# Will this change to a Trainium2 kernel pass its check?

The kernel runs 3 model parts in a row (pythia, phi, minicpm) on the 8 cores of one Trainium2 chip. It is written with Tile and Bass and kept as a source tree under src/, which a build step joins into one file. The check builds it, runs it in the instruction-level simulator with the race detector on, and compares the outputs with a reference. The source before the change passes.

## The change

~~~diff
--- a/src/common/exchange.py
+++ b/src/common/exchange.py
@@ -44,6 +44,11 @@
     def gather(self, flow, there, here, word, **sizes):
         self._broadcast(flow, there, here, repeat=word, sizes=sizes)
     def arrive(self, flow, *buffers):
+        if getattr(self, "diag", False):
+            for _ in range(7):
+                self.cc.wait_inc(flow.slot, 2, block_collective=True)
+            self.cc.wait_inc(flow.slot, flow.broadcast - 14, acquire=list(buffers), block_collective=True)
+            return
         self.cc.wait_inc(flow.slot, flow.broadcast, acquire=list(buffers))
     def reader(self, inst):
         return free_of(self.tc, inst, self.triggers, "the arrivals cover the data")
--- a/src/minicpm/config.py
+++ b/src/minicpm/config.py
@@ -21,7 +21,7 @@
 SCALE = 0.102062073
 Q = Chunks.every(10, KD)
 GATE_UP = Chunks(*((t, t + 3) for t in range(0, 18, 3)), (18, KD))
-GATED = 2
+GATED = 1
 DOWN = Chunks((0, 1), (1, 2), (2, 4), (4, 5))
 DOWN_EARLY = 3
 ROW_GC = 0
--- a/src/minicpm/front.py
+++ b/src/minicpm/front.py
@@ -65,6 +65,7 @@
 def send_new_latent(k):
     _to_sequences(k, k.kvrecv, k.kvsend)
 def send_queries(k):
+    k.xch.diag = True
     _to_sequences(k, k.qrecv, k.qsend)
 def second_cache(k):
     k.stream.run("minicpm_second_cache", loads.second_cache(k), row=SHORT)
--- a/src/phi/down.py
+++ b/src/phi/down.py
@@ -37,6 +37,8 @@
 def send_first(k):
     first = k.heir.x.shape[0]
     for tokens in (slice(0, first), slice(first, P)):
+        k.xch.diag = False
         scatter_partial(k, 0, tokens)
+    k.xch.diag = True
     k.xch.settle_broadcasts()
 
--- a/src/phi/out.py
+++ b/src/phi/out.py
@@ -22,6 +22,7 @@
 def sum0(k):
     pair_sum(k, k.rows_of[0].mine, k.recv[0][:], k.two[:], k.total[:, 0, :], letter="p")
 def send(k):
+    k.xch.diag = False
     scatter_partial(k, 1)
 def root0(k):
     to_root(k, 0)
~~~

## Review

The diff alters the arrival wait in src/common/exchange.py, the constant GATED in src/minicpm/config.py, and a diag flag set in three files. Where in src/ are arrive, diag, GATED and settle_broadcasts defined and used?

~~~text
$ grep -rnE '\.arrive\(|diag|GATED|settle_broadcasts|def arrive' src
src/pythia/down.py:68:        k.xch.settle_broadcasts()
src/common/partials.py:6:    k.xch.arrive(flow, recv[tokens])
src/common/exchange.py:46:    def arrive(self, flow, *buffers):
src/common/exchange.py:101:    def settle_broadcasts(self):
src/common/exchange.py:118:    k.xch.arrive(flow, there)
src/common/exchange.py:123:    k.xch.arrive(flow, whole)
src/common/exchange.py:126:    k.xch.arrive(flow, x)
src/phi/down.py:41:    k.xch.settle_broadcasts()
src/minicpm/config.py:24:GATED = 2
src/minicpm/plan.py:4:    B, BL, C, DOWN, DOWN_EARLY, FL, GATE_UP, GATED, H, HE, HL, HQ, KT_F, KV, NB, NL, Q, QW, REM, ROT, ROW, ROW_END, ST,
src/minicpm/plan.py:17:        "wg", lambda n: [P, 2, n, FL], lambda load: f"{'gate' if load < GATED else 'keys'} ffn",
src/minicpm/loads.py:4:    C, DOWN, DOWN_EARLY, FL, GATE_UP, GATED, KT_F, Q, QW, ROW_COS, ROW_GC, ROW_SIN,
src/minicpm/loads.py:32:    return gate_up(k, range(GATED))
src/minicpm/loads.py:34:    return gate_up(k, range(GATED, len(GATE_UP) - 1))
~~~

The grep listed three users of arrive in src/common/exchange.py, one in src/common/partials.py, and GATED in plan.py line 17 and loads.py lines 32 and 34. What does the exchange do with flow.slot, flow.broadcast and acquire?

~~~text
$ cat -n src/common/exchange.py | sed -n '1,80p'
1	from contextlib import contextmanager
2	from concourse import bass
3	from src.common.base import BF16, CORES, D, ENG, GROUPS, P
4	from src.common.order import free_of
5	from src.common.routes import arms
6	class Flow:
7	    def __init__(self, slot):
8	        self.slot = slot
9	        self.broadcast = 0
10	        self.pieces = 0
11	class Exchange:
12	    def __init__(self, tc, arena):
13	        self.tc, self.nc, self.arena, self.cc, self.ranks, self.triggers = tc, tc.nc, arena, None, {}, []
14	    def open(self, shared, flows, counted=1, own_barrier=False):
15	        self.collective = self.tc.collective(
16	            replica_groups=GROUPS, shared_outs=shared, sems=flows + counted, alternate_barrier_sems=own_barrier
17	        )
18	        self.cc = self.collective.__enter__()
19	        self.slots = list(self.cc.sems)
20	        self.spare = [self.slots.pop() for _ in range(counted)]
21	        self.sent = self.spare.pop() if counted else None
22	        self.triggers, self.sources, self.told, self.counted = [], [], 0, 0
23	    def close(self):
24	        assert not self.slots, "flows of the block that nothing uses"
25	        for view in self.sources:
26	            self.arena.check_view(view)
27	        self.collective.__exit__(None, None, None)
28	    @contextmanager
29	    def block(self, shared, flows, **kind):
30	        self.open(shared, flows, **kind)
31	        yield self
32	        self.close()
33	    def flow(self):
34	        return Flow(self.slots.pop(0))
35	    def _broadcast(self, flow, there, here, **word):
36	        flow.broadcast += self.cc.remote_dma_broadcast_einops(
37	            there, here, remote_sem=flow.slot, local_sem=self.sent, **word
38	        )
39	        self.triggers.append(self.cc.last_trigger)
40	        self.sources.append(here)
41	        self.counted += 1
42	    def scatter(self, flow, there, here, word, **sizes):
43	        self._broadcast(flow, there, here, rearrange=word, sizes=sizes)
44	    def gather(self, flow, there, here, word, **sizes):
45	        self._broadcast(flow, there, here, repeat=word, sizes=sizes)
46	    def arrive(self, flow, *buffers):
47	        self.cc.wait_inc(flow.slot, flow.broadcast, acquire=list(buffers))
48	    def reader(self, inst):
49	        return free_of(self.tc, inst, self.triggers, "the arrivals cover the data")
50	    def _send(self, flow, there, here, arm, target, counted=True):
51	        self.cc.remote_dma(
52	            there, here, remote_sem=flow.slot, local_sem=self.sent if counted else None, pid=arm.chip[target].pnc,
53	            routing_id=arm.chip[target].rid, dma_engine_mask=arm.mask(arm.rank, target),
54	        )
55	    def swap(self, flow, there, here, shared):
56	        for arm in arms(self.tc, ENG.Pool):
57	            other = arm.rank ^ 1
58	            self._send(flow, there(arm.rank), here(arm.rank), arm, other)
59	            self.cc.wait_inc(flow.slot, arm.engines(other, arm.rank), acquire=[shared])
60	    def give(self, flow, there, here, gives):
61	        for arm in arms(self.tc, ENG.Pool):
62	            other = arm.rank ^ 1
63	            if gives(arm.rank):
64	                self._send(flow, there, here, arm, other, counted=False)
65	            else:
66	                self.cc.wait_inc(flow.slot, arm.engines(other, arm.rank), acquire=[there])
67	    def to_root(self, sends, arrived=(), last=False):
68	        self.sources += [here for _, pieces in sends for _, here in pieces(0)]
69	        for arm in arms(self.tc, ENG.Pool):
70	            for flow, pieces in sends if arm.rank else ():
71	                for there, here in pieces(arm.rank):
72	                    self._send(flow, there, here, arm, 0)
73	            if arm.rank == 0:
74	                for flow, buffers in arrived:
75	                    pieces = flow.pieces + sum(len(to(0)) for of, to in sends if of is flow)
76	                    self.cc.wait_inc(flow.slot, pieces * arm.arrivals(), acquire=buffers)
77	            if last:
78	                told = self.told + sum(len(to(0)) for _, to in sends)
79	                self._settle(told * arm.engines(arm.rank, 0) if arm.rank else 0)
80	        for flow, pieces in sends:
~~~

The grep put settle_broadcasts at line 101 and the callers of arrive at lines 118, 123 and 126 of src/common/exchange.py. Which flows do those callers wait on, and what does settle_broadcasts wait for?

~~~text
$ cat -n src/common/exchange.py | sed -n '81,140p'
81	            flow.pieces += len(pieces(0))
82	            self.told += len(pieces(0))
83	    def all_to_root(self, flow, pieces, masks, arrived):
84	        self.sources += [here for _, here in pieces(0)]
85	        union = 0
86	        for mask in masks:
87	            union |= mask
88	        for arm in arms(self.tc, ENG.Pool):
89	            root = arm.chip[0]
90	            transfers = [
91	                bass.RemoteDMATransfer(
92	                    dma_engine_mask=mask, srcs=[bass.Src(here)],
93	                    dsts=[bass.Dst(there, rid=root.rid, pnc=root.pnc, write_sem=flow.slot.sem)],
94	                )
95	                for mask, (there, here) in zip(masks, pieces(arm.rank))
96	            ]
97	            self.cc.remote_dma_fused(transfers, local_sem=self.sent)
98	            if arm.rank == 0:
99	                self.cc.wait_inc(flow.slot, CORES * sum(mask.bit_count() for mask in masks), acquire=[arrived])
100	            self._settle((self.told * arm.engines(arm.rank, 0) if arm.rank else 0) + union.bit_count())
101	    def settle_broadcasts(self):
102	        assert not self.told
103	        count = self.counted * self.nc.gpsimd.remote_dma_broadcast_local_sem_inc
104	        self.cc.wait_inc(self.sent, count, acquire_for_writing=self.sources)
105	        self.sent, self.sources, self.counted = self.spare.pop(), [], 0
106	    def _settle(self, told):
107	        count = self.counted * self.nc.gpsimd.remote_dma_broadcast_local_sem_inc + told
108	        self.cc.wait_inc(self.sent, count, acquire_for_writing=self.sources, block_collective=True)
109	    def rank(self, queue):
110	        if queue not in self.ranks:
111	            self.ranks[queue] = queue.partition_id()
112	        return self.ranks[queue]
113	    def store(self, queue, out, here, row=None):
114	        return queue.dma_start(out=out, in_=here, cond=self.rank(queue) == 0, max_dma_last_dim=row)
115	def all_to_all(k, there, here, word, **sizes):
116	    flow = k.xch.flow()
117	    k.xch.scatter(flow, there, here, word, **sizes)
118	    k.xch.arrive(flow, there)
119	def all_gather(k, whole, parts, word):
120	    flow = k.xch.flow()
121	    for there, here in parts:
122	        k.xch.gather(flow, there, here, word)
123	    k.xch.arrive(flow, whole)
124	def hand_on(k, flow, x, mine):
125	    k.xch.gather(flow, x.rearrange("p (r f) -> p r f", r=CORES), mine, "R p f -> S p R f")
126	    k.xch.arrive(flow, x)
127	class Rows:
128	    def __init__(self, whole):
129	        self.whole = whole
130	        self.slots = whole.rearrange("p (r f) -> p r f", r=CORES)
131	    def store(self, xch, queue, out):
132	        return xch.store(queue, out, self.whole, row=2048)
133	class GatheredRows(Rows):
134	    def __init__(self, k, tiles, n):
135	        super().__init__(k.nc.dram_tensor(f"{k.NAME}_rows{n}", [P, D], BF16)[:, :])
136	        self.tiles, self.n = tiles, n
137	    @property
138	    def mine(self):
139	        return self.tiles[self.n][:]
140	    def pieces(self, a, b):
~~~

Exchange.arrive at lines 46 and 47 makes one wait_inc for flow.broadcast; the callers wait on their own new flow or one handed in. Whether 7 waits of 2 and one of flow.broadcast - 14 add up depends on wait_inc. Where is it defined, with block_collective and remote_dma_broadcast_local_sem_inc?

~~~text
$ grep -rnE 'def wait_inc|block_collective|remote_dma_broadcast_local_sem_inc|remote_dma_broadcast_remote_sem_inc|def remote_dma_broadcast' lib/concourse
(library or docs, not printed)
~~~

The grep pointed to lib/concourse/tile.py, where the collective's wait_inc stands at line 727 and its handling of block_collective runs to line 806. How does it count increments, and which duties and limits does a wait with block_collective=True carry?

~~~text
$ cat -n lib/concourse/tile.py | sed -n '727,806p'
(library or docs, not printed)
~~~

wait_inc in tile.py adds inc to the slot's announced total and, when blocking, executes on Pool and holds later sends of the collective. A partial wait of 2 may be met by different senders. The diff sets the flag on k.xch and nothing resets it but src/phi/out.py and src/phi/down.py, so the order of the models matters. In which order does src/main.py run the parts that use k.xch?

~~~text
$ cat -n src/main.py | sed -n '1,80p'
1	from src.common.program import run, shards_of
2	from src.minicpm.layer import MiniCPM
3	from src.phi.layer import Phi
4	from src.pythia.layer import Pythia
5	LAYERS = (Pythia, Phi, MiniCPM)
6	TIMELINE = (
7	    "pythia.head",
8	    "pythia.two",
9	    "pythia.up",
10	    "pythia.rest phi.fetch",
11	    "phi.hand pythia.down",
12	    "phi.stats0 pythia.second",
13	    "pythia.third phi.turn0 phi.stats1",
14	    "phi.totals pythia.fifth",
15	    "phi.turn1 phi.qkv0 pythia.sixth minicpm.meet",
16	    "phi.qkv1 pythia.end",
17	    "phi.up minicpm.early phi.open phi.up_more",
18	    "minicpm.fetch minicpm.hand phi.down0",
19	    "minicpm.more pythia.store_last minicpm.ready phi.out0 phi.sum0 phi.down1",
20	    "minicpm.gate phi.send minicpm.squares minicpm.start minicpm.rms minicpm.project",
21	    "minicpm.keys phi.root0",
22	    "minicpm.att0",
23	    "minicpm.att1",
24	    "minicpm.att2",
25	    "minicpm.values phi.store0 minicpm.mix phi.end minicpm.x2 phi.store1",
26	    "minicpm.ffn phi.closed",
27	)
28	def input_shard_spec():
29	    return shards_of(LAYERS)
30	def tile_stack_pythia_phi_minicpm_b_kernel(tc, ins, outs):
31	    run(tc, LAYERS, TIMELINE, ins, outs)
~~~

src/main.py orders phi.down0, phi.out0, phi.down1, phi.send, then minicpm.start and minicpm.keys. Which arrive of Phi falls between the flag's True and its False in src/phi/down.py and src/phi/out.py?

~~~text
$ cat -n src/phi/out.py | sed -n '1,60p'
1	from src.common.base import P
2	from src.common.exchange import hand_on
3	from src.common.reduce import pair_sum, pe_sum, split_sum
4	from src.phi.config import NL, TT
5	from src.phi.down import down_section, scatter_partial
6	def to_root(k, tt):
7	    rows = k.rows_of[tt]
8	    rows.keep(k.pool)
9	    k.xch.to_root([(k.root[tt], rows.pieces(0, NL))], [(k.root[tt], [rows.whole])])
10	def store(k, tt):
11	    k.rows_of[tt].store(k.xch, k.sp, k.out[tt * P : (tt + 1) * P, :])
12	def out0(k):
13	    k.xch.rank(k.act)
14	    k.act.preload_act_table_set("natural_log_exp_and_others")
15	    k.root = [k.xch.flow() for _ in range(TT)]
16	    xs = k.heir.xs[:]
17	    n = xs.shape[0]
18	    split_sum(k, xs, k.recv[0][0:n], k.two[0:n], k.total[0:n, 0, :])
19	    hand_on(k, k.xch.flow(), k.heir.x[:], xs)
20	def down1(k):
21	    down_section(k, 1)
22	def sum0(k):
23	    pair_sum(k, k.rows_of[0].mine, k.recv[0][:], k.two[:], k.total[:, 0, :], letter="p")
24	def send(k):
25	    scatter_partial(k, 1)
26	def root0(k):
27	    to_root(k, 0)
28	def end(k):
29	    acc = k.heir.banks[k.bank_number("last_sum")][:, 0:NL]
30	    pe_sum(k, acc, k.recv[1][:], group=False, start=True)
31	    k.add("v", k.rows_of[1].mine, acc, k.total[:, 1, :])
32	    to_root(k, 1)
~~~

Phi's hand_on at src/phi/out.py line 19 and MiniCPM's send_queries appear to run under the flag. The partial count of 2 stays the first hazard. The second hazard is GATED, which src/minicpm/loads.py uses at lines 32 and 34. Which loads does GATED move?

~~~text
$ cat -n src/minicpm/loads.py | sed -n '1,60p'
1	from src.common.base import D, P
2	from src.common.stream import load, one_each, row
3	from src.minicpm.config import (
4	    C, DOWN, DOWN_EARLY, FL, GATE_UP, GATED, KT_F, Q, QW, ROW_COS, ROW_GC, ROW_SIN,
5	)
6	def small(k):
7	    rows = [
8	        (k.rows[:, ROW_COS : ROW_COS + 16], k.ins["cos"][:, :]),
9	        (k.rows[:, ROW_SIN : ROW_SIN + 16], k.ins["sin"][:, :]),
10	        (k.rows[:, ROW_GC : ROW_GC + C], row(k.ins["g_c"][:])),
11	    ]
12	    columns = lambda name: k.ins[name][:].rearrange("(p t) -> p t", p=P)
13	    w_uk = load(k.wuk, (k.wuk[:], k.ins["w_uk"].rearrange("(p k) h e -> p k (h e)", p=P)))
14	    w_kv = load(k.wkv, (k.wkv[:], k.ins["w_kv"].rearrange("(p t) n -> p t n", p=P)))
15	    gains = one_each([k.gat, k.gmt], lambda n: columns(("g_a", "g_m")[n]))
16	    return [*gains, load(k.rows, *rows), w_uk, w_kv]
17	def long_rows(k, name, width, a, b, rows=slice(None)):
18	    return k.ins[name][rows, :].rearrange("(p t) n -> p (t n)", p=P)[:, a * width : b * width]
19	def w_q(k):
20	    return Q.loads(k.wq, lambda t, a, b: [(t[:], long_rows(k, "w_q", QW, a, b))])
21	def latents(k, i):
22	    source = k.ins["lat_past"].rearrange("b (p t) c -> b p (t c)", p=P)[i]
23	    return load(k.lat[i], (k.lat[i][:].rearrange("p t c -> p (t c)"), source))
24	def rope_keys(k, pair):
25	    source = k.ins["rot_past"][2 * pair : 2 * pair + 2].rearrange("b (p t) r -> (b p) (t r)", t=32)
26	    return load(k.rot[pair], (k.rot[pair][:].rearrange("p t r -> p (t r)"), source))
27	def gate_up(k, which):
28	    flat = lambda tile, j: tile[:, j].rearrange("p t n -> p (t n)")
29	    pieces = lambda t, a, b: [(flat(t, j), long_rows(k, name, FL, a, b)) for j, name in enumerate(("w_gate", "w_up"))]
30	    return GATE_UP.loads(k.wg, pieces, which)
31	def first_gates(k):
32	    return gate_up(k, range(GATED))
33	def other_gates(k):
34	    return gate_up(k, range(GATED, len(GATE_UP) - 1))
35	def w_down(k, which):
36	    pieces = lambda t, a, b: [(t[:].rearrange("p t n -> p (t n)"), long_rows(k, "w_down", D, a, b, slice(0, KT_F * P)))]
37	    return DOWN.loads(k.wd, pieces, which)
38	def early_cache(k):
39	    return [latents(k, 1), latents(k, 2)]
40	def first_cache(k):
41	    return [latents(k, 0), rope_keys(k, 0), rope_keys(k, 1)]
42	def second_cache(k):
43	    w_uv = load(k.wuv, (k.wuv[:], k.ins["w_uv"].rearrange("(p k) h e -> p k h e", p=P)))
44	    return [w_uv, *w_o(k), latents(k, 3)]
45	def w_o(k):
46	    rows = k.ins["w_o"].rearrange("(j q c) n -> q j (c n)", j=4, c=5)
47	    return [load(k.wo, *((k.wo[:, j].rearrange("p c n -> p (c n)"), rows[:, j]) for j in range(4)))]
48	def down_early(k):
49	    return w_down(k, range(DOWN_EARLY))
50	def down_begin(k):
51	    rest = load(k.wdr, (k.wdr[:], k.ins["w_down"][KT_F * P :, :]))
52	    tiles = k.ins["w_down"][0 : KT_F * P, :].rearrange("(p t) n -> p t n", p=P)
53	    last = one_each(k.wdl, lambda n: tiles[:, KT_F - 1, D // 2 * n : D // 2 * n + D // 2])
54	    return [*gate_up(k, [len(GATE_UP) - 1]), rest, *w_down(k, range(DOWN_EARLY, len(DOWN))), *last]
~~~

The first grep showed src/minicpm/plan.py line 17 giving wg tiles the life "gate ffn" below GATED and "keys ffn" from it on. Which tiles share or free their memory between gate and keys?

~~~text
$ cat -n src/minicpm/plan.py | sed -n '1,80p'
1	from src.common.arena import held
2	from src.common.base import CORES, D, F32, KD, P
3	from src.minicpm.config import (
4	    B, BL, C, DOWN, DOWN_EARLY, FL, GATE_UP, GATED, H, HE, HL, HQ, KT_F, KV, NB, NL, Q, QW, REM, ROT, ROW, ROW_END, ST,
5	)
6	GATE_UP_FOLLOWS = {n: f"phi.wdown{n}" for n in range(5)} | {5: "phi.wo0"}
7	LATENTS = (("fetch", "phi.wup0"), ("early", "phi.wqkv1"), ("early", "phi.wqkv2"), ("fetch", None))
8	TILES = {
9	    **Q.tiles("wq", lambda n: [P, n * QW], "hand project", follows=("phi.wup1", "phi.wup2").__getitem__),
10	    "wkv": held([P, KD, KV], "meet project"),
11	    "wuk": held([P, 2, HL * HE], "meet ready"),
12	    **{f"lat{i}": held([P, ST, C], f"{life} att2", follows=freed) for i, (life, freed) in enumerate(LATENTS)},
13	    **{f"rot{n}": held([P, 32, ROT], "fetch keys") for n in range(2)},
14	    "wuv": held([P, 2, H, HE], "more mix", follows="phi.wup3"),
15	    "wo": held([P, 4, 5, NL], "more mix", follows="phi.wup4"),
16	    **GATE_UP.tiles(
17	        "wg", lambda n: [P, 2, n, FL], lambda load: f"{'gate' if load < GATED else 'keys'} ffn",
18	        follows=GATE_UP_FOLLOWS.get,
19	    ),
20	    **DOWN.tiles("wd", lambda n: [P, n, D], lambda load: f"{'att2' if load < DOWN_EARLY else 'values'} ffn"),
21	    **{f"wdl{n}": held([P, D // 2], "values ffn") for n in range(2)},
22	    "wdr": held([REM, D], "values ffn"),
23	    "rows": held([1, ROW_END], "meet ready"),
24	    "gat": held([P, KD], "meet start"),
25	    "gmt": held([P, KD], "meet ffn"),
26	    "s4": held([P, B], "ready ffn"),
27	    "ranks": held([B, CORES], "ready keys", F32),
28	    "sel4": held([B, BL], "ready"),
29	    "sel": held([B, BL, 64], "ready att0"),
30	    "idp": held([P, 2, H], "ready att2"),
31	    "gcb": held([P, C], "ready att0"),
32	    "cm": held([B, KV], "ready keys", F32),
33	    "sm": held([B, ROT], "ready keys", F32),
34	    "rope": held([P, ROT], "ready project"),
35	    "cs": held([P, 2], "ready", F32),
36	    "nsin": held([P, 1], "ready", F32),
37	    "m7": held([B, 2], "ready", F32),
38	    "inbox": held([P, D + CORES * NB], "meet ffn"),
39	    "xs": held([B, NL], "meet ffn"),
40	    "xt": held([P, KD, B], "ready project"),
41	    "sqjunk": held([B, D // 2], "ready squares"),
42	    "ssum": held([B, 2], "ready rms", F32),
43	    "ra": held([B, 1], "ready project", F32),
44	    "rab": held([B, HQ], "ready project", F32),
45	    "rat": held([HQ, B], "project", F32),
46	    "wukt": held([HE, HL, 2, P], "ready project"),
47	    "qt": held([HQ, HL * B], "project"),
48	    "qsend": held([B, HL * ROW], "project ffn"),
49	    "kvsend": held([B, KV], "project ffn"),
50	    "qrecv": held([B, HL * ROW], "meet att0"),
51	    "kvrecv": held([B, KV], "meet keys"),
52	    "nrow": held([B, KV], "keys", F32),
53	    "nturn": held([B, ROT], "keys", F32),
54	    "dexp": held([B, CORES, KV], "keys att0"),
55	    "junk": held([P, C], "att0"),
56	    "ssq": held([P, 2], "att0", F32),
57	    "rst": held([P, 2], "att0", F32),
58	    "nscaled": held([P, 2, C], "att0", F32),
59	    "nlat": held([P, 2, C + ROT], "att0 att2"),
60	    "ncol": held([P, 2, 6], "att0"),
61	    "snew": held([P, 2], "att0 att2", F32),
62	    "qe": held([P, 2, BL, 64], "ready att2"),
63	    "qr": held([P, BL, 64], "ready att2"),
64	    **{f"kt{i}": held([P, ST, P, 2], f"{'keys' if i < 3 else 'att0'} att1") for i in range(BL)},
65	    "rott": held([P, BL * 4, P], "keys att1"),
66	    "pm": held([P, 8, P, 2], "att1 att2"),
67	    **{f"ptw{i}": held([P, 2, 8, H, 2], "att2") for i in range(2)},
68	    **{f"mx{i}": held([P, 4], "att0 att2", F32) for i in range(2)},
69	    **{f"m4{i}": held([P, 1], "att0 att2", F32) for i in range(2)},
70	    **{f"nb{i}": held([P, 1], "att0 att2", F32) for i in range(2)},
71	    **{f"sums{i}": held([P, 5], "att0 att2", F32) for i in range(2)},
72	    **{f"total{i}": held([P, 1], "att0 att2", F32) for i in range(2)},
73	    **{f"rs{i}": held([P, 1], "att0 att2", F32) for i in range(2)},
74	    **{f"rsb{i}": held([P, 2, H], "att0 att2", F32) for i in range(2)},
75	    **{f"dg{i}": held([P, 2, H], "att0 att2") for i in range(2)},
76	    "ctxt": held([P, 2, BL, H], "att0 values"),
77	    "mixrow": held([P, 640], "values ffn"),
78	    "mixt": held([P, 5, 4, B], "mix"),
79	    "part": held([P, NL], "mix ffn"),
80	    "x2s": held([B, KD, B], "mix ffn"),
~~~

plan.py lines 6 and 16 to 19 make wg1 follow phi.wdown1, and GATED=1 moves wg1 from the gate stage to the keys stage with other_gates at loads.py line 34. How does src/common/arena.py place a tile that follows another, and what does it do when the start moves later?

~~~text
$ cat -n src/common/arena.py | sed -n '1,80p'
1	from itertools import count, takewhile
2	from typing import NamedTuple
3	from src.common.base import BF16, F32, P
4	from src.common.packing import pack
5	SBUF_BYTES = 207 * 1024
6	BANK_BYTES = 2048
7	ALIGN = 32
8	WIDTH = {BF16: 2, F32: 4}
9	class Held(NamedTuple):
10	    shape: tuple
11	    first: str
12	    last: str
13	    dtype: object
14	    bufs: int
15	    follows: str | None
16	    @property
17	    def bytes(self):
18	        n = WIDTH[self.dtype]
19	        for width in self.shape[1:]:
20	            n *= width
21	        return -(-n // ALIGN) * ALIGN * self.bufs
22	def held(shape, life, dtype=BF16, bufs=1, follows=None):
23	    stages = life.split()
24	    return Held(tuple(shape), stages[0], stages[-1], dtype, bufs, follows)
25	def followers(plans):
26	    tiles = ((owner, name, tile) for owner, (tiles, _) in plans.items() for name, tile in tiles.items())
27	    return {(owner, name): tuple(tile.follows.split(".")) for owner, name, tile in tiles if tile.follows}
28	def lives(plans, timeline):
29	    steps = {stage: n for n, stages in enumerate(timeline) for stage in stages.split()}
30	    staged = {stage.split(".")[0] for stage in steps}
31	    out = {}
32	    for owner, (tiles, _) in plans.items():
33	        for name, tile in tiles.items():
34	            ends = (0, len(timeline))
35	            if owner in staged:
36	                ends = steps[f"{owner}.{tile.first}"], steps[f"{owner}.{tile.last}"]
37	            assert ends[0] <= ends[1], f"{owner}.{name} ends before it begins"
38	            out[owner, name] = (tile.bytes, *ends)
39	    return out
40	def every_second(plans):
41	    return [*plans][2::2]
42	class Arena:
43	    def __init__(self, ctx, tc, plans, timeline):
44	        self.plans, self.timeline, self.step, self.keys = plans, timeline, 0, {}
45	        self.lives = lives(plans, timeline)
46	        self.at = pack(self.lives, SBUF_BYTES, followers(plans), every_second(plans))
47	        self.sbuf = ctx.enter_context(tc.sbuf_pool(name="arena", bufs=1))
48	        self.psum = ctx.enter_context(tc.psum_pool(name="banks", bufs=1))
49	    def check(self, owner, name):
50	        _, first, last = self.lives[owner, name]
51	        assert first <= self.step <= last, f"{owner}.{name} is used in '{self.timeline[self.step]}', outside its life"
52	    def check_view(self, view):
53	        self.check(*self.keys[view.tensor.name])
54	    def tile(self, owner, name):
55	        held, label = self.plans[owner][0][name], f"{owner}_{name}"
56	        at = self.at[owner, name]
57	        tile = self.sbuf.tile(list(held.shape), held.dtype, name=label, tag=label, bufs=held.bufs, offset=at)
58	        self.keys[tile[:].tensor.name] = owner, name
59	        return tile
60	    def finish(self):
61	        unused = set(self.lives) - set(self.keys.values())
62	        assert not unused, f"tiles that nothing names: {sorted(unused)}"
63	    def bank_number(self, owner, purpose, at):
64	        n = self.plans[owner][1][purpose]
65	        for key in at if isinstance(at, list) else [] if at is None else [at]:
66	            n = n[key]
67	        return n
68	    def bank(self, owner, purpose, at, shape, dtype):
69	        n = self.bank_number(owner, purpose, at)
70	        return self.psum.tile(shape, dtype, name=f"{owner}_{purpose}_b{n}", offset=n * BANK_BYTES)
71	class Series:
72	    def __init__(self, scope, name, n):
73	        self.scope, self.name, self.n = scope, name, n
74	    def __len__(self):
75	        return self.n
76	    def __getitem__(self, i):
77	        if not 0 <= i < self.n:
78	            raise IndexError(f"{self.name}{i}")
79	        return getattr(self.scope, f"{self.name}{i}")
80	class Scope:
~~~

arena.py line 46 hands the lives and followers to pack from src/common/packing.py, which decides where bytes go. How does it handle followed tiles and tiles with changed lives?

~~~text
$ cat -n src/common/packing.py | sed -n '1,60p'
1	from random import Random
2	SEEDS, TRIALS = 10, 500
3	SLACK = 4096
4	ORDERS = (
5	    lambda t: (t[1], -t[2], -t[0]),
6	    lambda t: (-t[2], t[1], -t[0]),
7	    lambda t: (t[1] - t[2], -t[0]),
8	)
9	def place(tiles, order, capacity):
10	    busy = [[] for _ in range(1 + max(last for _, _, last, _ in tiles))]
11	    at = [0] * len(tiles)
12	    for n in order:
13	        size, first, last, top = tiles[n]
14	        low, high = 0, None
15	        for start, end in sorted(set().union(*busy[first : last + 1])):
16	            if min(start, capacity) - low >= size:
17	                if not top:
18	                    break
19	                high = min(start, capacity) - size
20	            low = max(low, end)
21	        else:
22	            if top and capacity - low >= size:
23	                high = capacity - size
24	        at[n] = low if high is None else high
25	        for taken in busy[first : last + 1]:
26	            taken.append((at[n], at[n] + size))
27	    return at
28	def clash(tiles, at):
29	    keys = sorted(range(len(tiles)), key=lambda n: at[n])
30	    for n, a in enumerate(keys):
31	        for b in keys[n + 1 :]:
32	            if at[b] >= at[a] + tiles[a][0]:
33	                break
34	            if tiles[a][1] <= tiles[b][2] and tiles[b][1] <= tiles[a][2]:
35	                return a, b
36	def improved(order, tiles, high, random):
37	    order, tiles = list(order), list(tiles)
38	    for tile in random.sample(high, min(len(high), 2)):
39	        n = order.index(tile)
40	        order.insert(random.randint(max(0, n - 60), max(0, n - 1)), order.pop(n))
41	    if random.random() < 0.5:
42	        a, b = random.randrange(len(order)), random.randrange(len(order))
43	        order[a], order[b] = order[b], order[a]
44	    if random.random() < 0.3:
45	        n = random.choice(high) if random.random() < 0.3 else random.randrange(len(tiles))
46	        tiles[n] = (*tiles[n][:3], not tiles[n][3])
47	    return order, tiles
48	def chained(named, follows):
49	    heads = {}
50	    for key in named:
51	        head = key
52	        while head in follows:
53	            assert named[follows[head]][2] < named[head][1], f"{head} begins before {follows[head]} ends"
54	            head = follows[head]
55	        heads[key] = head
56	    merged = {}
57	    for key, head in heads.items():
58	        size, first, last = named[key]
59	        before = merged.get(head, (size, first, last))
60	        merged[head] = max(size, before[0]), min(first, before[1]), max(last, before[2])
~~~

packing.py lines 48 to 60 merge a chain of followers into one life from its earliest start to its latest end, so wg1 joined to phi.wdown1 leaves that merged life unchanged. The open hazard is the partial wait; no line states the rule for a partial arrival wait. Does MiniCPM share Phi's Exchange, and hence the flag, and which lines use wg, other_gates and first_gates?

~~~text
$ grep -rnE 'xch\b.*=|\.xch,|xch\.close|heir\b.*=|k\.wg\b|first_gates|other_gates|FLOWS|_settle|all_to_root\(' src
src/pythia/down.py:86:    return k.rows_of[i].store(k.xch, k.sp, k.out[i * P : (i + 1) * P, :])
src/pythia/down.py:91:    k.xch.open(shared, 2 * NT, counted=NT, own_barrier=True)
src/pythia/down.py:112:    k.xch.close()
src/pythia/attention.py:53:    with k.xch.block([k.mixR[:]], 1, counted=0, own_barrier=True) as xch:
src/common/layer.py:10:        self.stream, self.xch, self.hands = Stream(tc), Exchange(tc, arena), Handshake(tc)
src/common/layer.py:16:        self.stream, self.xch, self.hands = core.stream, core.xch, core.hands
src/common/exchange.py:79:                self._settle(told * arm.engines(arm.rank, 0) if arm.rank else 0)
src/common/exchange.py:83:    def all_to_root(self, flow, pieces, masks, arrived):
src/common/exchange.py:100:            self._settle((self.told * arm.engines(arm.rank, 0) if arm.rank else 0) + union.bit_count())
src/common/exchange.py:106:    def _settle(self, told):
src/common/exchange.py:125:    k.xch.gather(flow, x.rearrange("p (r f) -> p r f", r=CORES), mine, "R p f -> S p R f")
src/common/exchange.py:132:        return xch.store(queue, out, self.whole, row=2048)
src/common/program.py:13:            one.heir, next_one.before = next_one, one
src/phi/layer.py:64:    k.xch.open(arrivals, TT + 3 + TT + 1 + k.heir.FLOWS, counted=2)
src/phi/out.py:11:    k.rows_of[tt].store(k.xch, k.sp, k.out[tt * P : (tt + 1) * P, :])
src/minicpm/config.py:39:FLOWS = 6
src/minicpm/layer.py:12:from src.minicpm.loads import early_cache, first_cache, first_gates, small, w_q
src/minicpm/layer.py:24:    k.stream.run("minicpm_gate", first_gates(k))
src/minicpm/layer.py:28:    FLOWS = config.FLOWS
src/minicpm/front.py:90:    k.stream.run("minicpm_main", loads.other_gates(k), left)
src/minicpm/ffn.py:35:            k.mm(out, k.h2t[:, t, :], GATE_UP.of(k.wg, t, 2)[:, :, a : a + w], start=t == 0)
src/minicpm/ffn.py:77:    k.xch.all_to_root(k.xch.flow(), pieces, OUT_ENGINES, k.orow[:])
src/minicpm/ffn.py:99:    k.xch.close()
src/minicpm/loads.py:30:    return GATE_UP.loads(k.wg, pieces, which)
src/minicpm/loads.py:31:def first_gates(k):
src/minicpm/loads.py:33:def other_gates(k):
~~~

The last grep showed src/common/layer.py line 16 taking core.xch, so MiniCPM likely shares Phi's Exchange and the flag; ffn.py line 35 uses wg and ffn.py line 99 closes. No line stated the detector's rule for partial arrivals, so that hazard stays open. Does the check report a semaphore race on the partial waits?

## Verdict

1. Under the flag, arrive in src/common/exchange.py replaces one non-executing wait for flow.broadcast by seven executing waits of 2 and one for the rest. GATED becomes 1.
2. Memory: wg1 moves from the gate stage to keys (plan.py line 17). It follows phi.wdown1, and packing.py lines 48 to 60 merge a chain from its earliest first stage to its latest last, so placement likely stays. Its load moves from minicpm_gate to minicpm_main, ahead of the ffn read in ffn.py line 35. Likely harmless.
3. Flag: layer.py line 16 takes core.xch, so the layers likely share it. By the timeline, hand_on (out.py line 19) falls between True in down.py and False in phi.send; send_queries then sets it again.
4. Blocking: each set is sent before its wait in program order. tile.py lines 771 to 773 warn of deadlock where a held send belongs to the awaited set, or where a peer depends on it to make its own counted sends; no such send was found, but Pool's final order was not seen.
5. Counts: before, the wait covered the whole flow, so every increment was needed. Now a wait for 2, 4 and so on can be met by whichever peers arrive first, and nothing read orders the peers' increments. The final wait still covers the data. One broadcast's increment and the detector's rule were not shown, so this stays open. It weighs most, and a semaphore race is likely.

Forecast: semaphore race.

## The check

~~~text
tile_stack_pythia_phi_minicpm_b.py: 48 modules, 2695 lines
E   concourse.bass_interp.WorkerRaceCondition: Worker process crashed during simulation: 1 (exit code 1), 2 (exit code 1), 3 (exit code 1), 4 (exit code 1), 5 (exit code 1), 6 (exit code 1)
E   Worker 1 raised bass_rust.SemaphoreRace: Pool (I-8002) waits for semaphore $124 collective_7_88 >= 82, which can be met by core 0 (I-7997) (incremented it to 82) and also by core 1 (I-7997) (incremented it to 90): on hardware the wait may pass after either.
E   (The other workers' errors are in this exception's `raised`, and on stderr.)
1 failed
~~~

## Finding the cause

The check raised SemaphoreRace on Pool's wait for semaphore $124 at 82, met by core 0 or core 1. Which other workers' messages does check.log give for the waits and the sends?

~~~text
$ grep -rnE 'SemaphoreRace|RaceCondition|can be met|src/.*\.py|exchange|I-8002|I-7997' check.log
30:bass_rust.SemaphoreRace: Pool (I-8002) waits for semaphore $124 collective_7_88 >= 82, which can be met by core 5 (I-7997) (incremented it to 82) and also by core 1 (I-7997) (incremented it to 90): on hardware the wait may pass after either.
44:bass_rust.SemaphoreRace: Pool (I-8002) waits for semaphore $124 collective_7_88 >= 82, which can be met by core 2 (I-7997) (incremented it to 82) and also by core 3 (I-7997) (incremented it to 88): on hardware the wait may pass after either.
58:bass_rust.SemaphoreRace: Pool (I-8002) waits for semaphore $124 collective_7_88 >= 82, which can be met by core 0 (I-7997) (incremented it to 82) and also by core 1 (I-7997) (incremented it to 90): on hardware the wait may pass after either.
72:bass_rust.SemaphoreRace: Pool (I-8002) waits for semaphore $124 collective_7_88 >= 82, which can be met by core 3 (I-7997) (incremented it to 82) and also by core 4 (I-7997) (incremented it to 92): on hardware the wait may pass after either.
86:bass_rust.SemaphoreRace: Pool (I-8002) waits for semaphore $124 collective_7_88 >= 82, which can be met by core 5 (I-7997) (incremented it to 82) and also by core 1 (I-7997) (incremented it to 90): on hardware the wait may pass after either.
100:bass_rust.SemaphoreRace: Pool (I-8002) waits for semaphore $124 collective_7_88 >= 82, which can be met by core 5 (I-7997) (incremented it to 82) and also by core 4 (I-7997) (incremented it to 92): on hardware the wait may pass after either.
114:E   concourse.bass_interp.WorkerRaceCondition: Worker process crashed during simulation: 1 (exit code 1), 2 (exit code 1), 3 (exit code 1), 4 (exit code 1), 5 (exit code 1), 6 (exit code 1)
115:E   Worker 1 raised bass_rust.SemaphoreRace: Pool (I-8002) waits for semaphore $124 collective_7_88 >= 82, which can be met by core 0 (I-7997) (incremented it to 82) and also by core 1 (I-7997) (incremented it to 90): on hardware the wait may pass after either.
~~~

check.log lines 30 to 100 show six workers raising on the same Pool wait for 82 on semaphore $124, with different pairs of cores able to meet it. Does one executing wait for the whole flow.broadcast remove the ambiguous counts while the Pool hold and GATED = 1 stay?

The message names Pool's instruction I-8002, a wait for semaphore $124 collective_7_88 at 82 or more. Core 0's I-7997 can lift it to 82, and on the same worker core 1's I-7997 lifts it to 90; the other workers name other pairs. The peers send the same broadcast to one slot with nothing that orders their increments. The old arrive announced the whole flow.broadcast, so every increment was needed. The change set this off in arrive of src/common/exchange.py with the loop of seven waits of 2 and block_collective=True: each makes Pool wait for a part of the arrivals, and whichever peer comes first meets it. The flow behind $124 was not named; under the flag it is likely hand_on or send_queries.

~~~diff
--- a/src/common/exchange.py
+++ b/src/common/exchange.py
@@ -45,9 +45,7 @@
         self._broadcast(flow, there, here, repeat=word, sizes=sizes)
     def arrive(self, flow, *buffers):
         if getattr(self, "diag", False):
-            for _ in range(7):
-                self.cc.wait_inc(flow.slot, 2, block_collective=True)
-            self.cc.wait_inc(flow.slot, flow.broadcast - 14, acquire=list(buffers), block_collective=True)
+            self.cc.wait_inc(flow.slot, flow.broadcast, acquire=list(buffers), block_collective=True)
             return
         self.cc.wait_inc(flow.slot, flow.broadcast, acquire=list(buffers))
     def reader(self, inst):
~~~

The check likely passes: one executing wait for the full flow.broadcast needs every peer's increments, so no single core can meet it alone. Pool still holds later sends, and GATED stays 1. The remaining risk is a deadlock from the executing wait or a fault from the later wg1 load, which the race may have hidden.

~~~text
tile_stack_pythia_phi_minicpm_b.py: 48 modules, 2693 lines
Relative error of output 0 in the simulator: 3.905e-03
Relative error of output 1 in the simulator: 5.744e-03
Relative error of output 2 in the simulator: 7.361e-03
1 passed
~~~

## Why

Under the flag, the changed arrive in src/common/exchange.py made Pool execute seven waits of 2 and one for flow.broadcast - 14 on flow.slot. The check raised SemaphoreRace: Pool's I-8002 waited for semaphore $124 collective_7_88 at 82 or more, which, on worker 1, I-7997 of core 0 (to 82) or of core 1 (to 90) could meet. Other workers named other pairs of cores for that wait. One executing wait for the whole flow.broadcast in place of the eight passed, with GATED = 1 and the flag kept. The runs do not show which flow $124 served, nor whether the other partial waits would race too.

In these runs, splitting a flow's arrivals into executing partial waits failed, while one wait for the whole flow.broadcast held, non-executing before the change and executing under the flag in the version that passed.

Read before the verdict: src/common/exchange.py:1-80, src/common/exchange.py:81-140, lib/concourse/tile.py:727-806, src/main.py:1-80, src/phi/out.py:1-60, src/minicpm/loads.py:1-60, src/minicpm/plan.py:1-80, src/common/arena.py:1-80, src/common/packing.py:1-60.
